# Will this change to a Trainium2 kernel pass its check?

The kernel runs 4 model parts in a row (lintf, samvit, mingru, tinystar) on the 8 cores of one Trainium2 chip. It is written with Tile and Bass and kept as a source tree under src/, which a build step joins into one file. The check builds it, runs it in the instruction-level simulator with the race detector on, and compares the outputs with a reference. The source before the change passes.

## The change

~~~diff
--- a/src/schedule.py
+++ b/src/schedule.py
@@ -40,7 +40,6 @@
         groups[16:16] = [tin_loads.past(ins, "k"), tin_loads.past(ins, "v")]
         take = Stream(k, groups, ORDER).take
         setup.first(k, take)
-        take(2)
         setup.zeros(k)
         lintf(k, take)
         samvit(k, take)
@@ -107,16 +106,15 @@
     take(6)
     first_half_output(k)
     tables.use(k, "gelu")
+    with section(k, "min_gain") as s:
+        vectors.columns(k, s, "mingru", 0)
+        stats.fold_gain(k, s)
+    with section(k, "tin_pair_keys") as s:
+        tin_keys.pair_keys(k, s)
     with section(k, "sam_mlp") as s:
         sam_second.mlp(k, s)
     exchange.pair_swap(k, "sums", [(k.t["sam_recv"][:], k.t["sam_send"][:])])
-    with section(k, "tin_pair_keys") as s:
-        tin_keys.pair_keys(k, s)
     tables.use(k, "ln_exp")
-    with section(k, "min_cols") as s:
-        vectors.columns(k, s, "mingru", 0)
-    with section(k, "min_gain") as s:
-        stats.fold_gain(k, s)
 def mingru(k, take):
     with section(k, "sam_finish") as s:
         stats.normed(k, s, sam_second.finish(k, s, 4))
--- a/src/setup.py
+++ b/src/setup.py
@@ -7,10 +7,10 @@
     for name in vectors.ROWS:
         k.dve.memset(k.t[f"vec_{name}"][:], 0.0)
     vectors.load(k, "first", k.act)
-    pid, x = k.sp.partition_id(), k.t["lin_x"]
-    for half in range(2):
-        k.sp.dma_start(out=x[half * 64 : half * 64 + 64, :], in_=k.ins["lintf_x"][ds(pid * 64 + half * 512, 64), :])
-    take(1, queue=k.act)
+    pid = k.sp.partition_id()
+    rows = k.ins["lintf_x"][:, :].rearrange("(h r) n -> h r n", h=2)[:, ds(pid * 64, 64), :]
+    k.sp.dma_start(out=k.t["lin_x"][:], in_=rows)
+    take(3)
     tables.use(k, "ln_exp")
     vectors.load(k, "lintf", k.act)
     with section(k, "consts") as s:
~~~

## Review

The diff moves the min_cols and min_gain work ahead of sam_mlp, drops the section min_cols, moves tin_pair_keys before the swap, and reworks take counts and the lin_x load. This look at src/schedule.py asks what order of sections, takes and table uses surrounds the first hunk.

~~~text
$ cat -n src/schedule.py | sed -n '1,80p'
1	from contextlib import ExitStack
2	from src import outputs, setup
3	from src.common import arena, consts, exchange, rows, tables, vectors
4	from src.common.kit import Kit
5	from src.common.ring import Ring
6	from src.common.section import section
7	from src.common.stream import Stream
8	from src.lintf import loads as lin_loads
9	from src.lintf import mix, norm_in, query, state
10	from src.lintf import plan as lin_plan
11	from src.lintf import second as lin_second
12	from src.mingru import gates, own, stats
13	from src.mingru import loads as min_loads
14	from src.mingru import plan as min_plan
15	from src.mingru import second as min_second
16	from src.samvit import attention as sam_attention
17	from src.samvit import bias as sam_bias
18	from src.samvit import loads as sam_loads
19	from src.samvit import plan as sam_plan
20	from src.samvit import project_in
21	from src.samvit import second as sam_second
22	from src.tinystar import attention as tin_attention
23	from src.tinystar import keys as tin_keys
24	from src.tinystar import loads as tin_loads
25	from src.tinystar import plan as tin_plan
26	from src.tinystar import queries
27	from src.tinystar import second as tin_second
28	SLOTS = 16
29	FLAT = "p a b -> p (a b)"
30	ORDER = [*range(16), 0, 6, 7, 8, 9, 10, 11, 12, 13, 1, 2]
31	PLANS = (consts.PLAN, vectors.PLAN, lin_plan.TENSORS, sam_plan.TENSORS, min_plan.TENSORS, tin_plan.TENSORS)
32	def run(tc, ins, outs):
33	    with ExitStack() as es:
34	        k = Kit(tc, ins, outs)
35	        es.enter_context(arena.placed(k, PLANS, SLOTS, min_plan.APART))
36	        k.gathers = outputs.gathers(k)
37	        es.enter_context(exchange.opened(k, k.gathers))
38	        es.enter_context(tc.manual_schedule())
39	        groups = [*lin_loads.loads(ins), *sam_loads.loads(ins), *min_loads.loads(ins), *tin_loads.loads(ins)]
40	        groups[16:16] = [tin_loads.past(ins, "k"), tin_loads.past(ins, "v")]
41	        take = Stream(k, groups, ORDER).take
42	        setup.first(k, take)
43	        take(2)
44	        setup.zeros(k)
45	        lintf(k, take)
46	        samvit(k, take)
47	        mingru(k, take)
48	        tinystar(k, take)
49	def lintf(k, take):
50	    with section(k, "lin_in") as s:
51	        state.run(k, s, norm_in.run(k, s, norm_in.stats(k, s)))
52	    exchange.all_gather(k, "state", k.t["lin_parts"][:], k.t["lin_part"][:].rearrange(FLAT), "R p c -> S p R c")
53	    take(7, sent="lin_part")
54	    with section(k, "lin_q") as s:
55	        query.run(k, s)
56	    with section(k, "sam_bias_in") as s:
57	        sam_bias.prepare(k, s)
58	    vectors.load(k, "samvit", k.pool)
59	    vectors.load(k, "mingru", k.pool)
60	    with section(k, "cols_lintf") as s:
61	        vectors.columns(k, s, "lintf", 2)
62	    k.filler = sam_bias.filler(k)
63	    with section(k, "lin_attend1") as s:
64	        x2 = lin_second.output(k, s, 1, mix.mixed(k, s, 1, mix.state(k, s)))
65	        ready = lin_second.normed(k, s, 1, *x2)
66	        tables.use(k, "gelu")
67	        ring = Ring(*lin_plan.REST[1]["ring"])
68	        sam_bias.collect(k, s, ring)
69	        lin_second.down(k, s, ring, 1, x2[0], lin_second.up(k, s, ring, ready))
70	    tables.use(k, "ln_exp")
71	    with section(k, "cols_samvit") as s:
72	        vectors.columns(k, s, "samvit", 3)
73	def first_half_mixed(k):
74	    with section(k, "lin_mixed0") as s:
75	        mix.mixed(k, s, 0)
76	def first_half_output(k):
77	    with section(k, "lin_output0") as s:
78	        lin_second.output(k, s, 0, None)
79	def first_half_norm(k):
80	    with section(k, "lin_norm0") as s:
~~~

The first part showed setup.first, take(2), setup.zeros, then lintf; the vectors.load for mingru is on k.pool at line 59; the placing of tiles comes from arena.placed with PLANS. This look asks how lines 80 to 159 of schedule.py order the takes, sections and mingru work around the second hunk.

~~~text
$ cat -n src/schedule.py | sed -n '80,159p'
80	    with section(k, "lin_norm0") as s:
81	        lin_second.normed(k, s, 0, None, None)
82	def first_half_mlp(k):
83	    with section(k, "lin_mlp0") as s:
84	        ring = Ring(*lin_plan.REST[0]["ring"])
85	        marks = lin_second.up(k, s, ring)
86	        tables.use(k, "ln_exp")
87	        m = lin_second.down(k, s, ring, 0, None, marks)
88	        rows.to_rows(k, s, k.t["lin_y0"], k.t["lin_rows0"][:], lin_plan.REST[0]["rows"], [m])
89	        s.holds(k.t["lin_rows0"])
90	def samvit(k, take):
91	    with section(k, "sam_norm") as s:
92	        project_in.normed(k, s)
93	    with section(k, "sam_kv") as s:
94	        project_in.keys_values(k, s)
95	    exchange.pair_swap(k, "kv", [(k.t["sam_k"][:, 1], k.t["sam_k"][:, 0]), (k.t["sam_v"][64:128, :], k.t["sam_v"][0:64, :])])
96	    take(4)
97	    with section(k, "sam_q") as s:
98	        project_in.queries(k, s)
99	        rows.to_rows(k, s, k.t["lin_y1"], k.t["lin_rows1"][:], lin_plan.REST[1]["rows"])
100	        s.holds(k.t["lin_rows1"], k.t["lin_y1"])
101	    outputs.send(k, "y0", 1)
102	    vectors.load(k, "tinystar", k.pool)
103	    first_half_mixed(k)
104	    with section(k, "sam_attention") as s:
105	        sam_second.attend(k, s, sam_attention.run(k, s))
106	    exchange.pair_swap(k, "hidden_in", [(k.t["sam_hh"][:, 1], k.t["sam_hh"][:, 0])])
107	    take(6)
108	    first_half_output(k)
109	    tables.use(k, "gelu")
110	    with section(k, "sam_mlp") as s:
111	        sam_second.mlp(k, s)
112	    exchange.pair_swap(k, "sums", [(k.t["sam_recv"][:], k.t["sam_send"][:])])
113	    with section(k, "tin_pair_keys") as s:
114	        tin_keys.pair_keys(k, s)
115	    tables.use(k, "ln_exp")
116	    with section(k, "min_cols") as s:
117	        vectors.columns(k, s, "mingru", 0)
118	    with section(k, "min_gain") as s:
119	        stats.fold_gain(k, s)
120	def mingru(k, take):
121	    with section(k, "sam_finish") as s:
122	        stats.normed(k, s, sam_second.finish(k, s, 4))
123	    exchange.all_gather(k, "normed", k.t["min_h"][:], k.t["min_sh"][:].rearrange(FLAT), "R p c -> S p R c")
124	    exchange.all_gather(k, "x", k.t["min_x"][:], k.t["sam_y"][:, 0:4, :].rearrange(FLAT), "R p c -> S p R c")
125	    take(1, arrived="min_h")
126	    first_half_norm(k)
127	    tables.use(k, "silu")
128	    with section(k, "sam_rows") as s:
129	        rows.to_rows(k, s, k.t["sam_y"], k.t["sam_rows"][:], sam_plan.ROWS)
130	        s.holds(k.t["sam_y"], k.t["sam_rows"], k.t["ident"])
131	    with section(k, "tin_cols") as s:
132	        vectors.columns(k, s, "tinystar", 1)
133	    with section(k, "tin_turn") as s:
134	        tin_keys.turn(k, s, range(6))
135	    with section(k, "min_gates") as s:
136	        gates.run(k, s)
137	    tables.use(k, "gelu")
138	    exchange.all_to_all(k, "z", k.t["min_z"][:], k.t["min_zs"][:].rearrange(FLAT), "R p (S c) -> S p R c")
139	    take(4, sent="min_zs")
140	    with section(k, "min_own") as s:
141	        own.run(k, s)
142	    first_half_mlp(k)
143	    outputs.send(k, "y1")
144	    outputs.send(k, "y0", 0)
145	    with section(k, "tin_pair_values") as s:
146	        tin_keys.pair_values(k, s)
147	    take(2)
148	    outputs.store(k, "y1")
149	    outputs.store(k, "y0")
150	    with section(k, "min_attend") as s:
151	        min_second.attend(k, s)
152	    with section(k, "min_mlp") as s:
153	        min_second.mlp(k, s)
154	    tables.use(k, "ln_exp")
155	def tinystar(k, take):
156	    with section(k, "tin_attention") as s:
157	        ready = queries.normed(k, s)
158	        q = queries.spread_heads(k, s, ready)
159	        mk, mv = queries.new_key_value(k, s)
~~~

The diff replaces two sections, min_cols and min_gain, by one section that runs vectors.columns and then stats.fold_gain. This look at src/common/section.py asks what a section does on entry and exit, and whether work inside one section loses an ordering that the section boundary gave.

~~~text
$ cat -n src/common/section.py | sed -n '1,60p'
1	from contextlib import contextmanager
2	NAMES = ("pe", "act", "dve", "pool")
3	class Lane:
4	    def __init__(self, name, engine, sem, done):
5	        self.engine, self.sem, self.done, self.n, self.passed = engine, sem, done, 0, {}
6	        self.serial = name == "pool"
7	    def wait(self, *marks):
8	        for lane, n in filter(None, marks):
9	            if self.passed.get(id(lane), 0) < n:
10	                self.engine.wait_ge(lane.sem, n)
11	                self.passed[id(lane)] = n
12	    def count(self, inst, last=()):
13	        inst.then_inc(self.sem, 1)
14	        self.n += 1
15	        if last:
16	            self.done.setdefault((self.sem, self.n), []).extend(t[:] for t in last)
17	        return self, self.n
18	    def __getattr__(self, name):
19	        call = getattr(self.engine, name)
20	        def counted(*args, after=(), last=(), **kw):
21	            self.wait(*after, (self, self.n) if self.serial else None)
22	            return self.count(call(*args, **kw), last)
23	        return counted
24	class Section:
25	    def __init__(self, k):
26	        self.done, self.held = {}, []
27	        self.lanes = [Lane(n, getattr(k, n), k.sems[n], self.done) for n in NAMES]
28	        self.pe, self.act, self.dve, self.pool = self.lanes
29	    def holds(self, *tensors):
30	        self.held += [t[:] for t in tensors]
31	    def close(self):
32	        for lane in self.lanes:
33	            if lane.n:
34	                self.done.setdefault((lane.sem, lane.n), []).extend(self.held)
35	@contextmanager
36	def section(k, name):
37	    s = Section(k)
38	    with k.tc.tile_critical(name=name, done=s.done):
39	        yield s
40	        s.close()
~~~

The section named min_gain calls stats.fold_gain in the new order directly after vectors.columns in the same section. This look at src/mingru/stats.py asks which tiles and engines fold_gain reads and writes, and whether it reads what vectors.columns writes.

~~~text
$ cat -n src/mingru/stats.py | sed -n '1,60p'
1	from src.common import mm, norm, vectors
2	from src.common.arena import bank
3	from src.common.kit import ACT, OP, P
4	from src.mingru import plan
5	from src.mingru.config import EPS, KT, WIDTH
6	def fold_gain(k, s):
7	    w = k.w["min_w3"]
8	    for kt in range(KT):
9	        s.dve.tensor_scalar(w[:, kt], w[:, kt], vectors.column(k, "mingru_g_a", kt), None, OP.mult)
10	    s.dve.tensor_scalar(k.t["min_halfb"][:], vectors.column(k, "mingru_b_f"), 1.5, 0.5, OP.add, OP.mult)
11	    s.holds(k.slot_of["min_w3"], k.t["min_halfb"], k.t["cols_mingru"])
12	def normed(k, s, m):
13	    x, sq, rs, sh = k.t["sam_y"][:, 0:KT, :], k.t["min_ssq"], k.t["min_srs"], k.t["min_sh"]
14	    m = s.act.activation(sq[:], x, ACT.Square, after=[m])
15	    var = bank(k, plan.STATS, [P, 64])
16	    m = mm.chain(s.pe, ((var, k.t["ones"][:], sq[:, kt, :]) for kt in range(KT)), after=[m])
17	    m = norm.inverse_root(k, s, rs[:], var, 1.0 / WIDTH, EPS, [m], last=[k.banks[plan.STATS]])
18	    m = s.dve.tensor_tensor(sh[:], x, norm.spread(rs[:], KT, 64), OP.mult, after=[m])
19	    s.holds(k.t["sam_y"], sq, rs, sh, k.t["ones"], k.t[EPS])
20	    return m
~~~

Two hunks call into vectors: vectors.columns for mingru and vectors.load in setup.first. This look at src/common/vectors.py asks how the columns are made, which tiles they use and what orders them after the loads.

~~~text
$ cat -n src/common/vectors.py | sed -n '1,70p'
1	from src.common import mm
2	from src.common.arena import bank
3	from src.common.kit import BF, F32, P
4	ROWS = {
5	    "first": (("lintf_g_a", 4), ("lintf_b_a", 4), ("lintf_b_k", 4), ("lintf_b_v", 4)),
6	    "lintf": (("lintf_b_q", 4), ("lintf_b_o", 4), ("lintf_g_m", 4), ("lintf_b_m", 4), ("lintf_b_mup", 16), ("lintf_b_mdown", 4)),
7	    "samvit": (("samvit_g_a", 6), ("samvit_b_a", 6), ("samvit_b_q", 6), ("samvit_b_k", 6), ("samvit_b_v", 6), ("samvit_b_o", 6),
8	               ("samvit_g_m", 6), ("samvit_b_m", 6), ("samvit_b_up", 12), ("samvit_b_down", 6)),
9	    "mingru": (("mingru_g_a", 4), ("mingru_b_u", 1), ("mingru_b_f", 1), ("mingru_b_o", 4), ("mingru_g_m", 4)),
10	    "tinystar": (("tinystar_g_a", 6), ("tinystar_b_a", 6), ("tinystar_b_q", 6), ("tinystar_b_kk", 1), ("tinystar_b_vv", 1), ("tinystar_b_o", 6),
11	                 ("tinystar_g_m", 6), ("tinystar_b_m", 6), ("tinystar_b_up", 3), ("tinystar_b_down", 6)),
12	}
13	COLUMNS = {"first": 8, "lintf": 16, "samvit": 48, "mingru": 14, "tinystar": 40}
14	PLACE = {name: (layer, sum(n for _, n in rows[:i])) for layer, rows in ROWS.items() for i, (name, _) in enumerate(rows)}
15	def load(k, layer, queue):
16	    vec, sem, done, n = k.t[f"vec_{layer}"], k.sems["vectors_pool" if queue is k.pool else "vectors"], {}, 0
17	    with k.tc.tile_critical(name=f"vec_{layer}", done=done):
18	        for name, rows in ROWS[layer]:
19	            at = PLACE[name][1]
20	            if name[:-1] in k.ins:
21	                pieces = [(vec[at : at + 1, c * 64 : c * 64 + 64], k.ins[name[:-1]][None, :]) for c in range(2)]
22	            else:
23	                pieces = [(vec[at : at + rows, :], k.ins[name].rearrange("(c n) -> c n", n=P))]
24	            for dst, src in pieces:
25	                queue.dma_start(out=dst, in_=src).then_inc(sem, 16)
26	                n += 16
27	        done[(sem, n)] = [vec[:]]
28	def column(k, name, chunk=0):
29	    layer, at = PLACE[name]
30	    return k.t[f"cols_{layer}"][:, at + chunk : at + chunk + 1]
31	def spread(k, name, lo, hi, n):
32	    layer, at = PLACE[name]
33	    return k.t[f"cols_{layer}"][:, at + lo : at + hi].unsqueeze(2).broadcast_to([P, hi - lo, n])
34	def bias_mm(k, out, name, chunk, n):
35	    layer, at = PLACE[name]
36	    return out, k.t[f"vec_{layer}"][:], k.t["ident"][:, at + chunk : at + chunk + 1].broadcast_to([P, n])
37	def bias_row_mm(k, out, name, chunk, m):
38	    layer, at = PLACE[name]
39	    return out, k.t["ident"][:, at + chunk : at + chunk + 1].broadcast_to([P, m]), k.t[f"vec_{layer}"][:]
40	PLAN = [("const", f"vec_{layer}", [P, P], BF) for layer in ROWS] + [("const", f"cols_{layer}", [P, n], F32) for layer, n in COLUMNS.items()]
41	def columns(k, s, layer, b):
42	    tp = bank(k, b, [P, P], BF)
43	    m = mm.transposes(s.pe, [(tp, k.t[f"vec_{layer}"][:])], k.t["ident"][:])
44	    cols = k.t[f"cols_{layer}"]
45	    s.dve.tensor_copy(cols[:], tp[:, 0 : COLUMNS[layer]], after=[m])
46	    s.holds(k.t[f"vec_{layer}"], cols, k.t["ident"], k.banks[b])
~~~

A call through Lane (section.py lines 20 to 23) waits on the marks passed as after, and on its own count only for pool; columns writes cols_mingru on s.dve at line 45, fold_gain reads it as a scalar operand on s.dve at line 9 with no after. This asks whether the documentation orders a DVE scalar operand read after the previous DVE write.

~~~text
$ grep -rnE '[Ss]calar (operand|pointer|port|AP|read)|same.engine|back.to.back|prefetch|in.order|pipelin|drain|read.after.write|RAW' docs
(library or docs, not printed)
~~~

Section.py lines 20 to 23 gave no self-wait to dve, and the stats lines 8 to 10 carry no after. This grep over src asks which other DVE tensor_scalar or scalar_tensor_tensor lines take a per-partition column as operand, and whether they wait on a DVE producer.

~~~text
$ grep -rnE 'def take|def zeros|def first|def tick|tensor_scalar\(|scalar_tensor_tensor\(|vectors\.columns\(|vectors\.column\(|"min_w3"|min_halfb|fold_gain|vec_mingru|cols_mingru' src
src/samvit/bias.py:30:        s.dve.tensor_scalar(sel[:, i, :], select[:], k.t["sam_bpair"][:, i : i + 1], None, OP.mult)
src/schedule.py:61:        vectors.columns(k, s, "lintf", 2)
src/schedule.py:72:        vectors.columns(k, s, "samvit", 3)
src/schedule.py:73:def first_half_mixed(k):
src/schedule.py:76:def first_half_output(k):
src/schedule.py:79:def first_half_norm(k):
src/schedule.py:82:def first_half_mlp(k):
src/schedule.py:117:        vectors.columns(k, s, "mingru", 0)
src/schedule.py:119:        stats.fold_gain(k, s)
src/schedule.py:132:        vectors.columns(k, s, "tinystar", 1)
src/common/norm.py:15:    return s.dve.tensor_scalar(out, in_, g, b, OP.mult, OP.add, after=after)
src/common/norm.py:25:        m = s.dve.scalar_tensor_tensor(src, spread(tot, nd, n), -1.0 / width, x, OP.mult, OP.add, after=[m, after[0]], last=[k.banks[banks[0]]])
src/common/stream.py:46:    def take(self, n, sent=None, arrived=None, queue=None):
src/common/ring.py:4:    def take(self):
src/setup.py:6:def first(k, take):
src/setup.py:21:def zeros(k):
src/mingru/gates.py:7:    h, w = k.t["min_h"], k.w["min_w3"]
src/mingru/gates.py:11:    s.holds(h, k.slot_of["min_w3"])
src/mingru/gates.py:15:    m = s.act.activation(th[:], f, ACT.Tanh, bias=k.t["min_halfb"][:], scale=0.5, after=[mf], last=[k.banks[plan.F]])
src/mingru/gates.py:16:    ms = s.dve.tensor_scalar(shut[:], th[:], -0.5, 0.5, OP.mult, OP.add, after=[m])
src/mingru/gates.py:17:    mk = s.dve.tensor_scalar(keep[:], th[:], 0.5, 0.5, OP.mult, OP.add)
src/mingru/gates.py:19:    mu = s.dve.scalar_tensor_tensor(feed[:], u, vectors.column(k, "mingru_b_u"), shut[:], OP.add, OP.mult, after=[mu, ms], last=[k.banks[plan.U]])
src/mingru/gates.py:25:    s.holds(th, feed, side, keep, shut, trail, zs, k.t["min_halfb"], k.t["cols_mingru"])
src/mingru/stats.py:6:def fold_gain(k, s):
src/mingru/stats.py:7:    w = k.w["min_w3"]
src/mingru/stats.py:9:        s.dve.tensor_scalar(w[:, kt], w[:, kt], vectors.column(k, "mingru_g_a", kt), None, OP.mult)
src/mingru/stats.py:10:    s.dve.tensor_scalar(k.t["min_halfb"][:], vectors.column(k, "mingru_b_f"), 1.5, 0.5, OP.add, OP.mult)
src/mingru/stats.py:11:    s.holds(k.slot_of["min_w3"], k.t["min_halfb"], k.t["cols_mingru"])
src/mingru/plan.py:10:    ("const", "min_halfb", [P, 1], F32),
src/mingru/loads.py:3:    yield [("min_w3", side_by_side(*(ins["mingru_w_" + c] for c in "yuf")))]
src/mingru/second.py:15:    s.holds(*(k.t[n] for n in ("ident", "ones", EPS, "vec_mingru", "cols_mingru")))
src/lintf/norm_in.py:14:    marks = [s.dve.tensor_scalar(xn[:, at], x[:, at], mv[:, 0:1], rs[:], OP.subtract, OP.mult, after=[m]) for at in halves]
src/lintf/norm_in.py:15:    vectors.columns(k, s, "first", plan.COLS)
src/lintf/norm_in.py:21:        g_, b_ = vectors.column(k, "lintf_g_a", j), vectors.column(k, "lintf_b_a", j)
src/lintf/state.py:10:    return [s.dve.scalar_tensor_tensor(out[:, at], z[:, at], 0.0, tmp[:, at], OP.max, OP.add, after=[m]) for at, m in zip(spans, marks)]
~~~

The documentation grep pointed to docs/trainium-docs/engines/02-vector-engine.md lines 313 to 325, where a drain is said not to make a read after write on the same engine safe. This look asks how far that rule reaches and which semaphore makes it safe.

~~~text
$ cat -n docs/trainium-docs/engines/02-vector-engine.md | sed -n '306,345p'
(library or docs, not printed)
~~~

The src grep showed that src/lintf/norm_in.py line 15 also runs columns and picks out columns at line 21, inside the section that schedule.py line 50 opens. This look asks whether that neighbour waits on its own DVE mark before the columns are read.

~~~text
$ cat -n src/lintf/norm_in.py | sed -n '1,40p'
1	from src.common import mm, norm, vectors
2	from src.common.arena import bank
3	from src.common.kit import BF, OP, P
4	from src.lintf import plan
5	from src.lintf.config import EPS, KT
6	def stats(k, s):
7	    x, st, mv, rs = (k.t["lin_" + n] for n in ("x", "st", "mv", "rs"))
8	    a = s.dve.bn_stats(st[:], x[:])
9	    a = s.dve.bn_aggr(mv[:], st[:], after=[a])
10	    return norm.inverse_root(k, s, rs[:], mv[:, 1:2], 1.0, EPS, [a])
11	def run(k, s, m):
12	    x, st, mv, rs, xn, h = (k.t["lin_" + n] for n in ("x", "st", "mv", "rs", "xn", "h"))
13	    halves = (slice(0, 256), slice(256, 512))
14	    marks = [s.dve.tensor_scalar(xn[:, at], x[:, at], mv[:, 0:1], rs[:], OP.subtract, OP.mult, after=[m]) for at in halves]
15	    vectors.columns(k, s, "first", plan.COLS)
16	    mm.idle(k, s, 2, plan.TP[0], [m])
17	    ready = []
18	    for j in range(KT):
19	        tp = bank(k, plan.TP[j], [P, P], BF)
20	        b = mm.transposes(s.pe, [(tp, xn[:, j * P : j * P + P])], k.t["ident"][:], after=[marks[j // 2]])
21	        g_, b_ = vectors.column(k, "lintf_g_a", j), vectors.column(k, "lintf_b_a", j)
22	        ready.append(norm.affine(s, ("dve", "act")[j % 2], h[:, j, :], tp, g_, b_, [b, (s.dve, s.dve.n)]))
23	    mm.idle(k, s, 3, plan.K)
24	    s.holds(x, st, mv, rs, xn, h, *(k.banks[b] for b in plan.TP), k.t["ident"], k.t["cols_first"], k.t[EPS])
25	    return ready
~~~

The grep placed Stream.take at src/common/stream.py line 46; the diff replaces take(1, queue=k.act) plus take(2) with take(3). This look asks what queue, semaphore and count each take uses by default, and whether the number of loads taken stays the same.

~~~text
$ cat -n src/common/stream.py | sed -n '1,80p'
1	from math import prod
2	from src.common.arena import SLOT
3	from src.common.kit import P
4	RUN = 512
5	SEMS = 4
6	PATTERNS = {1: ("p (a) -> p a",), 2: ("p (a b) -> p a b",), 3: ("p (a b c) -> p a b c",)}
7	def whole(src, *shape):
8	    return [(lambda v: v, src)], shape
9	def strips(src, *shape):
10	    n = shape[-1]
11	    return [(lambda v, c=c: v[:, :, c : min(c + RUN, n)], src[:, :, c : min(c + RUN, n)]) for c in range(0, n, RUN)], shape
12	def cols(w, lo=0, hi=None):
13	    hi = w.shape[1] if hi is None else hi
14	    return strips(w[:, lo:hi].rearrange("(k p) n -> p k n", p=P), w.shape[0] // P, hi - lo)
15	def rows(w, lo, hi):
16	    return strips(w[lo * P : hi * P, :].rearrange("(k p) n -> p k n", p=P), hi - lo, w.shape[1])
17	def side_by_side(*ws):
18	    kk, n = ws[0].shape
19	    pieces = [(lambda v, i=i: v[:, :, i, :], w[:, :].rearrange("(k p) n -> p k n", p=P)) for i, w in enumerate(ws)]
20	    return pieces, (kk // P, len(ws), n)
21	class Stream:
22	    def __init__(self, k, groups, order):
23	        self.k, self.groups, self.order, self.next = k, list(groups), order, 0
24	        self.sems = [k.tc.alloc_semaphore(f"load{i}") for i in range(SEMS)]
25	        self.gates = k.tc.alloc_semaphore("gate")
26	    def load(self, queue):
27	        k, i, group, sem = self.k, self.order[self.next], self.groups[self.next], self.sems[self.next % SEMS]
28	        slot, at, n, done = k.slots[i], 0, 0, {}
29	        with k.tc.tile_critical(name=f"load{self.next}", done=done):
30	            for name, (pieces, shape) in group:
31	                size = prod(shape)
32	                view = slot[:, at : at + size].rearrange(*PATTERNS[len(shape)], **dict(zip("abc", shape)))
33	                for select, src in pieces:
34	                    queue.dma_start(out=select(view), in_=src).then_inc(sem, 16)
35	                    n += 16
36	                k.w[name], k.slot_of[name] = view, slot
37	                at += size
38	            assert at <= SLOT, group
39	            done[(sem, n)] = [slot[:]]
40	        self.next += 1
41	    def gate(self, name, sent):
42	        k, t = self.k, self.k.t[name][:]
43	        with k.tc.tile_critical(name=f"gate_{name}", done={(self.gates, 1): [t]}):
44	            (k.sp.clobber_nop if sent else k.sp.keepalive_nop)([k.sp.lower_ap(t)])
45	            k.sp.nop().then_inc(self.gates, 1)
46	    def take(self, n, sent=None, arrived=None, queue=None):
47	        if sent or arrived:
48	            self.gate(sent or arrived, bool(sent))
49	        for _ in range(n):
50	            self.load(queue or self.k.sp)
~~~

The grep placed first at src/setup.py line 6 and zeros at line 21. This look asks what else setup.first does before and after the lin_x load.

~~~text
$ cat -n src/setup.py | sed -n '1,50p'
1	from concourse.bass import ds
2	from src.common import consts, mm, tables, vectors
3	from src.common.section import section
4	from src.samvit import bias as sam_bias
5	from src.tinystar import keys as tin_keys
6	def first(k, take):
7	    for name in vectors.ROWS:
8	        k.dve.memset(k.t[f"vec_{name}"][:], 0.0)
9	    vectors.load(k, "first", k.act)
10	    pid, x = k.sp.partition_id(), k.t["lin_x"]
11	    for half in range(2):
12	        k.sp.dma_start(out=x[half * 64 : half * 64 + 64, :], in_=k.ins["lintf_x"][ds(pid * 64 + half * 512, 64), :])
13	    take(1, queue=k.act)
14	    tables.use(k, "ln_exp")
15	    vectors.load(k, "lintf", k.act)
16	    with section(k, "consts") as s:
17	        mm.idle(k, s, 18, 0, [consts.make(k, s)])
18	        s.holds(k.banks[0])
19	    k.dve.memset(k.t["lin_v"][:, :, 128:129], 1.0)
20	    k.dve.memset(k.t["lin_sbd"][:], 0.0)
21	def zeros(k):
22	    k.pid = k.pool.partition_id()
23	    k.pool.memset(k.t["sam_q"][:], 0.0)
24	    sam_bias.load(k, k.pool)
25	    with section(k, "masks") as s:
26	        tin_keys.masks(k, s)
~~~

Line 325 reports stale reads, measured on trn2 in the default relaxed mode, for a one-column tensor_reduce result that the very next DVE op takes as its scalar operand with no semaphore between; norm_in line 22 waits on s.dve.n; setup and stream kept the count at three loads. Lines 333 to 343 give when an instruction is held. This asks how the page and detector treat unheld writer and reader. Pair_keys tiles, banks and lin_x shape acceptance stay open.

~~~text
$ cat -n docs/trainium-docs/engines/02-vector-engine.md | sed -n '344,410p'
(library or docs, not printed)
~~~

From line 344 on, the page names for the detector a report of hangs (line 354), and does not state how it treats an unwaited read after write. The question for the run is whether the detector reports cols_mingru at src/mingru/stats.py line 9.

## Verdict

1. The change moves the mingru columns and fold_gain ahead of sam_mlp and joins sections min_cols and min_gain into one; it moves pair_keys before sam_mlp and makes lin_x one DMA and the first three loads one take.
2. In src/common/vectors.py line 45, s.dve copies into cols_mingru. In src/mingru/stats.py lines 9 and 10, s.dve reads its columns.
3. Before, these lay in two tile_critical blocks (src/common/section.py line 38), whose declared done marks and held cols_mingru likely let Tile put a wait between them.
4. Now both lie in one block. Section.py line 21 waits on the marks in after, and on its own count for pool alone. fold_gain passes no after and columns returns no mark, so nothing orders read after write. src/lintf/norm_in.py line 22 does pass (s.dve, s.dve.n) for the same pattern.
5. The chip page (02-vector-engine.md line 325) reports stale reads, measured on trn2 in the default relaxed mode, where a DVE op takes as its scalar operand the one-column tensor_reduce result of the DVE op right before it and no semaphore lies between; it leaves raw Bass to place that semaphore. Here a scalar operand read directly follows the DVE copy. This weighs most: a data race.
6. Loads: src/common/stream.py line 49 takes three groups in the same order; the first moves from act to sp. No take lies between the old and new places of fold_gain, so min_w3 is named by the same takes.
7. Open: whether dma_start accepts the three-dimensional source for lin_x, and where pair_keys tiles and banks lie beside sam_mlp. Both weigh less.

Forecast: data race.

## The check

~~~text
tile_stack_lintf_samvit_mingru_tinystar.py: 50 modules, 1525 lines
E   concourse.bass_interp.WorkerRaceCondition: Worker process crashed during simulation: 1 (exit code 1), 2 (exit code 1), 3 (exit code 1), 4 (exit code 1), 5 (exit code 1), 7 (exit code 1), 8 (exit code 1)
E   Worker 1 raised bass_rust.RaceCondition: Single-core race (core 0)
E   READ(timed_kernel/cols_mingru_108) without proper synchronization with prior op WRITE(timed_kernel/cols_mingru_108) which is DVE instruction #73, but this READ is only synchronized with DVE instructions through #72.
E   Prior Instruction I-1880 : DVE TensorCopy wait:S[lane_pe]>=49 out=[dt.float32@timed_kernel/cols_mingru_108_set:[[14, 128], [1, 14]]] in=[dt.bfloat16@bank0_set:[[1024, 128], [1, 14]]]  update:S[lane_dve]++1 layer=timed_kernel
E   Current Instruction I-1881 : DVE TensorScalarPtr wait:S[load2]>=144 out=[dt.bfloat16@timed_kernel/slot14_245_set:[[4608, 128], [1, 384]]] in=[dt.bfloat16@timed_kernel/slot14_245_set:[[4608, 128], [1, 384]], dt.float32@timed_kernel/cols_mingru_108_set:[[14, 128], [1, 1]]] op0=AluOpType.mult reverse0=False op1=AluOpType.bypass reverse1=False apply_transpose=False is_tensor_scalar_addr=False is_scalar_tensor_tensor=False is_tensor_tensor_scan=False negate_second_output=False  update:S[lane_dve]++1 layer=timed_kernel
E   Prior WRITE AP: PhysicalAccessPattern(ap=[[14, 128], [1, 14]], offset=0, dtype=dt.float32, dynamic_ap_info=None, memref='timed_kernel/cols_mingru_108', memsetref='timed_kernel/cols_mingru_108_set', shape_register=None, bass_ap=None)
E   Current READ AP: PhysicalAccessPattern(ap=[[14, 128], [1, 1]], offset=0, dtype=dt.float32, dynamic_ap_info=None, memref='timed_kernel/cols_mingru_108', memsetref='timed_kernel/cols_mingru_108_set', shape_register=None, bass_ap=None)
E   Shadow view of prior WRITE:923
E   Shadow view of current READ:925
E   Prior Instruction Traceback:
E     File "test_sim_stack_lintf_samvit_mingru_tinystar.py", line 1161, in test_tile_stack_lintf_samvit_mingru_tinystar
E       _rtest()
E     File "test_sim_stack_lintf_samvit_mingru_tinystar.py", line 867, in test_tile_stack_lintf_samvit_mingru_tinystar
E       _ret = tile_stack_lintf_samvit_mingru_tinystar_kernel(tc, ins, outs)
E     File "src/main.py:6, in tile_stack_lintf_samvit_mingru_tinystar_kernel
E       schedule__run(tc, ins, outs)
E     File "src/schedule.py:45, in schedule__run
E       schedule__samvit(k, take)
E     File "src/schedule.py:110, in schedule__samvit
E       common_vectors__columns(k, s, "mingru", 0)
E     File "src/common/vectors.py:45, in common_vectors__columns
E       s.dve.tensor_copy(cols[:], tp[:, 0 : common_vectors__COLUMNS[layer]], after=[m])
E     File "src/common/section.py:22, in counted
E       return self.count(call(*args, **kw), last)
E   Current Instruction Traceback:
E     File "test_sim_stack_lintf_samvit_mingru_tinystar.py", line 1161, in test_tile_stack_lintf_samvit_mingru_tinystar
E       _rtest()
E     File "test_sim_stack_lintf_samvit_mingru_tinystar.py", line 867, in test_tile_stack_lintf_samvit_mingru_tinystar
E       _ret = tile_stack_lintf_samvit_mingru_tinystar_kernel(tc, ins, outs)
E     File "src/main.py:6, in tile_stack_lintf_samvit_mingru_tinystar_kernel
E       schedule__run(tc, ins, outs)
E     File "src/schedule.py:45, in schedule__run
E       schedule__samvit(k, take)
E     File "src/schedule.py:111, in schedule__samvit
E       mingru_stats__fold_gain(k, s)
E     File "src/mingru/stats.py:9, in mingru_stats__fold_gain
E       s.dve.tensor_scalar(w[:, kt], w[:, kt], common_vectors__column(k, "mingru_g_a", kt), None, common_kit__OP.mult)
E     File "src/common/section.py:22, in counted
E       return self.count(call(*args, **kw), last)
E   caused by RuntimeError: in instruction I-1881: OpDebugInfo(OpDebugInfoData { op_name: None, tensorizer_id: None, filename: Some("tile_stack_lintf_samvit_mingru_tinystar.py"), lineno: Some(51), bass_funcname: Some("common_section__Lane.__getattr__.<locals>.counted"), kernel_name: Some("test_tile_stack_lintf_samvit_mingru_tinystar:timed_kernel"), 
E   (The other workers' errors are in this exception's `raised`, and on stderr.)
1 failed
~~~

## Finding the cause

The detector did report cols_mingru: the tensor_copy is DVE instruction 73, and the read at stats.py line 9 is synchronized through 72. The body of pair_keys is still unread. This asks where pair_keys and lin_x occur, and how src spells a wait of s.dve on itself.

~~~text
$ grep -rnE 'def pair_keys|tin_kp|lin_x"|dve\.wait|s\.dve\.n|"min_halfb"|tin_pair|APART' src
src/tinystar/keys.py:26:def pair_keys(k, s):
src/schedule.py:35:        es.enter_context(arena.placed(k, PLANS, SLOTS, min_plan.APART))
src/schedule.py:112:    with section(k, "tin_pair_keys") as s:
src/schedule.py:143:    with section(k, "tin_pair_values") as s:
src/setup.py:12:    k.sp.dma_start(out=k.t["lin_x"][:], in_=rows)
src/mingru/gates.py:15:    m = s.act.activation(th[:], f, ACT.Tanh, bias=k.t["min_halfb"][:], scale=0.5, after=[mf], last=[k.banks[plan.F]])
src/mingru/gates.py:21:    s.dve.wait(m, my)
src/mingru/gates.py:25:    s.holds(th, feed, side, keep, shut, trail, zs, k.t["min_halfb"], k.t["cols_mingru"])
src/mingru/stats.py:10:    s.dve.tensor_scalar(k.t["min_halfb"][:], vectors.column(k, "mingru_b_f"), 1.5, 0.5, OP.add, OP.mult)
src/mingru/stats.py:11:    s.holds(k.slot_of["min_w3"], k.t["min_halfb"], k.t["cols_mingru"])
src/mingru/plan.py:10:    ("const", "min_halfb", [P, 1], F32),
src/mingru/plan.py:29:APART = [(("lin_x2", "lin_hn", "lin_hid", "lin_y0"), ("min_own", "min_zs")), (("lin_x2", "lin_hn"), ("min_th", "min_feed", "min_side", "min_keep", "min_shut", "min_trail"))]
src/lintf/norm_in.py:22:        ready.append(norm.affine(s, ("dve", "act")[j % 2], h[:, j, :], tp, g_, b_, [b, (s.dve, s.dve.n)]))
src/lintf/plan.py:3:    ("even", "lin_x", [P, 512], BF),
src/lintf/second.py:7:    x, mix, x2, x2b = k.t["lin_x"], k.t["lin_mix"], k.t["lin_x2"], k.t["lin_x2b"]
~~~

The diff moves pair_keys of tin_keys ahead of sam_mlp, and tin_keys is src/tinystar/keys.py by the imports of schedule.py line 23. This look asks which tiles, banks and weights pair_keys uses.

~~~text
$ cat -n src/tinystar/keys.py | sed -n '1,60p'
1	from src.common import mm
2	from src.common.arena import bank
3	from src.common.kit import BF, OP, P
4	from src.common.ring import Ring
5	from src.tinystar import plan
6	from src.tinystar.config import FAR, MAIN, PAIRS
7	def masks(k, s):
8	    m = k.t["tin_masks"]
9	    view = m[:].rearrange("p i (c a h) -> p i c a h", c=PAIRS, a=2)
10	    z = s.pool.memset(m[:], 0.0)
11	    s.pool.memset(view[0:64, 0, :, 1, :], FAR, after=[z])
12	    s.pool.memset(view[64:128, 0, :, 0, :], FAR)
13	    by_seq = m[:, 1].rearrange("p (b h) -> p b h", h=12)
14	    s.pool.affine_select(by_seq, by_seq, [[-1, 12], [0, 12]], OP.is_equal, FAR, base=0, channel_multiplier=1)
15	    for name in ("q", "kn", "vn"):
16	        s.pool.memset(k.t["tin_" + name][:], 0.0)
17	    s.holds(m, *(k.t["tin_" + n] for n in ("q", "kn", "vn")))
18	def pair_up(k, s, name, slot):
19	    main = k.w[name].rearrange("p (c a) (j e) -> p c a j e", a=2, e=64)
20	    dst = slot[:, 0:3840].rearrange("p (c j a e) -> p c j a e", c=PAIRS, j=MAIN, a=2)
21	    for a in range(2):
22	        s.pool.tensor_copy(dst[:, :, :, a, :], main[:, :, a])
23	    k.w[name + "2"], k.w[name + "2_tail"] = dst, slot[:, 3840:4608].rearrange("p (c e) -> p c e", c=PAIRS)
24	    s.holds(slot, k.slot_of[name])
25	    return k.w[name + "2_tail"]
26	def pair_keys(k, s):
27	    tail = pair_up(k, s, "tin_k", k.slot_of["lin_wo"])
28	    for a in (0, 64):
29	        s.pool.tensor_copy(tail[:, :, a : a + 64], k.w["tin_k_tail"])
30	def turn(k, s, pairs):
31	    main, tail, kt, tt = k.w["tin_k2"], k.w["tin_k2_tail"], k.t["tin_kt"], k.t["tin_tt"]
32	    ring = Ring(*plan.TURN)
33	    for c in pairs:
34	        b, credit = ring.take()
35	        ps = bank(k, b, [P, 6, P], BF)
36	        tiles = [(ps[:, j, :], main[:, c, j].rearrange("p a e -> p (a e)")) for j in range(MAIN)] + [(ps[:, MAIN, :], tail[:, c, :])]
37	        m = mm.transposes(s.pe, tiles, k.t["ident"][:], after=credit)
38	        copy = (s.dve.tensor_copy, s.act.copy)[c % 2]
39	        copy(kt[:, c], ps[:, 0:MAIN], after=[m])
40	        ring.free(b, copy(tt[:, c], ps[:, MAIN]))
41	    s.holds(kt, tt, k.t["ident"], k.slot_of["lin_wo"], *(k.banks[b] for b in plan.TURN))
42	def pair_values(k, s):
43	    tail = pair_up(k, s, "tin_v", k.slot_of["tin_k"])
44	    s.pool.memset(tail, 0.0)
45	    for a in (0, 64):
46	        s.pool.tensor_copy(tail[a : a + 64, :, a : a + 64], k.w["tin_v_tail"][a : a + 64])
~~~

The placing of tiles comes from arena.placed, imported from src/common/arena.py in schedule.py line 3. This look asks whether tiles of different phases share bytes through fixed offsets or through Tile pools that order reuse themselves.

~~~text
$ cat -n src/common/arena.py | sed -n '1,70p'
1	from contextlib import contextmanager
2	from src.common.kit import BF, F32, P
3	PRIVATE = ("const", "recv", "keys")
4	SHARED = ("even", "odd")
5	SLOT = 4608
6	def size_of(shape, dtype):
7	    n = 4 if dtype == F32 else 2
8	    for s in shape[1:]:
9	        n *= s
10	    return (n + 31) // 32 * 32
11	def layout(plans, slots):
12	    end = {r: 0 for r in PRIVATE + SHARED}
13	    spots = {}
14	    for plan in plans:
15	        at = {r: end[r] if r in PRIVATE else 0 for r in end}
16	        for region, name, shape, dtype, *over in plan:
17	            assert name not in spots, name
18	            if over:
19	                spots[name] = spots[over[0]]
20	                continue
21	            spots[name] = (region, at[region])
22	            at[region] += size_of(shape, dtype)
23	        for r in end:
24	            end[r] = max(end[r], at[r])
25	    base, total = {}, slots * SLOT * 2
26	    for r in PRIVATE + SHARED:
27	        base[r], total = total, total + end[r]
28	    return {name: base[region] + at for name, (region, at) in spots.items()}, total
29	def check_apart(plans, spots, apart):
30	    size = {name: size_of(shape, dtype) for plan in plans for _, name, shape, dtype, *_ in plan}
31	    for ones, others in apart:
32	        for a in ones:
33	            for b in others:
34	                assert spots[a] + size[a] <= spots[b] or spots[b] + size[b] <= spots[a], (a, b)
35	@contextmanager
36	def placed(k, plans, slots, apart=()):
37	    nc = k.nc
38	    spots, total = layout(plans, slots)
39	    check_apart(plans, spots, apart)
40	    with nc.sbuf_tensor("arena", [P, total // 2], BF) as arena:
41	        base = nc.lookup_mloc(arena).addr
42	        for plan in plans:
43	            for _, name, shape, dtype, *_ in plan:
44	                k.t[name] = nc.alloc_sbuf_tensor_at(name, list(shape), dtype, offset=base + spots[name])
45	        k.slots = [nc.alloc_sbuf_tensor_at(f"slot{i}", [P, SLOT], BF, offset=base + i * SLOT * 2) for i in range(slots)]
46	        k.banks = [nc.alloc_psum_tensor(f"bank{i}", [P, 512], F32) for i in range(8)]
47	        yield
48	def bank(k, i, shape, dtype=F32, base=0):
49	    n = 1
50	    for s in shape[1:]:
51	        n *= s
52	    ap = k.banks[i][:, :]
53	    if dtype == BF:
54	        ap = ap.bitcast(BF)
55	    ap = ap[base : base + shape[0], 0:n]
56	    if len(shape) == 3:
57	        ap = ap.rearrange("p (a b) -> p a b", a=shape[1])
58	    return ap
~~~

The grep showed s.dve.wait at gates.py line 21 and s.dve.n only at norm_in.py line 22; lin_x is filled at setup.py line 12, no line shows how its shape is accepted. Pair_keys runs on pool into the lin_wo slot, after lin_output0 at line 108. The question is whether a wait before the first read clears the check.

The detector names a READ of cols_mingru by a DVE TensorScalarPtr, I-1881 (src/mingru/stats.py line 9), against the WRITE by the DVE TensorCopy just before it, I-1880 (src/common/vectors.py line 45), DVE instruction #73, while the read is synchronized through #72. The read carries only a wait on load2. The change put vectors.columns and stats.fold_gain into one section at src/schedule.py lines 109 to 111. A section is one tile_critical block (src/common/section.py line 38), and inside it Lane.counted waits only on marks in after, and on its own count for pool alone (line 21). Before, the two lay in separate blocks, where Tile likely ordered them. fold_gain gives no mark, so the copy to cols_mingru is not awaited.

~~~diff
--- a/src/mingru/stats.py
+++ b/src/mingru/stats.py
@@ -5,6 +5,7 @@
 from src.mingru.config import EPS, KT, WIDTH
 def fold_gain(k, s):
     w = k.w["min_w3"]
+    s.dve.wait((s.dve, s.dve.n))
     for kt in range(KT):
         s.dve.tensor_scalar(w[:, kt], w[:, kt], vectors.column(k, "mingru_g_a", kt), None, OP.mult)
     s.dve.tensor_scalar(k.t["min_halfb"][:], vectors.column(k, "mingru_b_f"), 1.5, 0.5, OP.add, OP.mult)
~~~

The DVE waits on its own count before the first read of cols_mingru, so the reported race should go away and the merged section stays. The check likely passes; the acceptance of the lin_x transfer was already shown by the build, while values after this point are unseen.

~~~text
tile_stack_lintf_samvit_mingru_tinystar.py: 50 modules, 1526 lines
Relative error of output 0 in the simulator: 2.576e-03
Relative error of output 1 in the simulator: 3.557e-03
Relative error of output 2 in the simulator: 4.698e-03
Relative error of output 3 in the simulator: 5.228e-03
1 passed
~~~

## Why

The changed src/schedule.py ran vectors.columns and stats.fold_gain in one section, min_gain. Within it, src/common/vectors.py line 45 writes cols_mingru on DVE, and src/mingru/stats.py line 9 reads it on DVE with no mark in after; src/common/section.py line 21 adds a wait on the lane's own count for pool alone. The run raised RaceCondition: the write was DVE instruction #73, the read synchronized through #72. With s.dve.wait((s.dve, s.dve.n)) added ahead of the reads and the rest of the change kept, the check passed, so the missing wait accounts for the failure. To carry away: for the cols_mingru write and fold_gain's reads, one section without a wait on the DVE lane's own count failed, while two separate sections, or one section with that wait, passed.

Read before the verdict: src/schedule.py:1-80, src/schedule.py:80-159, src/common/section.py:1-60, src/mingru/stats.py:1-60, src/common/vectors.py:1-70, docs/trainium-docs/engines/02-vector-engine.md:306-345, src/lintf/norm_in.py:1-40, src/common/stream.py:1-80, src/setup.py:1-50, docs/trainium-docs/engines/02-vector-engine.md:344-410.
